# Will this change to a Trainium2 kernel pass its check?

The kernel runs 3 model parts in a row (ditxl, bertb, codegen350) on the 8 cores of one Trainium2 chip. It is written with Tile and Bass and kept as a source tree under src/, which a build step joins into one file. The check builds it, runs it in the instruction-level simulator with the race detector on, and compares the outputs with a reference. The source before the change passes.

## The change

~~~diff
--- a/src/common/sems.py
+++ b/src/common/sems.py
@@ -4,7 +4,7 @@
     "own1 sent2 own2 at_pe at_max at_row at_exp at_pv at_mix"
 ).split()
 DITXL = (
-    "w_q w_v b1_pe b1_dve rows_m rows_1 rows_d co_pe co_dve md_pe md_act md_dve md_h md_ha x_m1 x_m2 sd_st sd_ag "
+    "w_q w_v b1_pe b1_dve rows_m rows_1 rows_d co_pe co_dve md_pe md_act md_dve md_h x_m1 x_m2 sd_st sd_ag "
     "sd_act ln_nm ln_ev ln_tp qk_pe qk_act qk_dve qv_pe qv_act qt_pe qt_act qt_dve own_pe own_dve x_mix0 x_mix1 "
     "op0_pe op0_dve op0_act op1_pe op1_dve op1_act x_h2_00 x_h2_01 x_h2_02 x_h2_10 x_h2_11 x_h2_12 up_pe up_act dn_pe dn_dve x_ff_00 x_ff_01 "
     "x_ff_02 x_ff_10 x_ff_11 x_ff_12 rd_pe rd_dve ro_pe ro_act x_y0_0 x_y0_1"
--- a/src/ditxl/columns.py
+++ b/src/ditxl/columns.py
@@ -6,7 +6,7 @@
     k.pe.wait_ge(s.rows_1, 16)
     ps = k.bank(bank, dt=BF)[:, : c.M1]
     k.pe.transpose(ps, t.d_rows1[:], t.ident[: c.M1, : c.M1]).then_inc(s.b1_pe, 1)
-    k.dve.wait_ge(s.b1_pe, 1)
+    k.dve.wait_ge(s.b1_pe, 2)
     k.dve.tensor_scalar(t.d_b1[:, 9:18], ps[:, 9:18], 1.0, None, ALU.add)
     k.dve.tensor_copy(t.d_b1[:, 0:9], ps[:, 0:9]).then_inc(s.b1_dve, 1)
 def columns(k, bank):
@@ -20,6 +20,6 @@
     t, s = k.t, k.s
     k.dve.wait_ge(s.co_dve, 1)
     k.dve.tensor_copy(t.d_bm[:], t.d_cols[:, 0:36]).then_inc(s.co_dve, 1)
-    k.dve.wait_ge(s.co_dve, 2)
+    k.dve.wait_ge(s.co_dve, 4)
     k.dve.tensor_scalar(t.d_bm[:, 18:27], t.d_cols[:, 18:27], 1.0, None, ALU.add).then_inc(s.co_dve, 1)
 
--- a/src/ditxl/heads.py
+++ b/src/ditxl/heads.py
@@ -9,8 +9,8 @@
     a, s, pe = heads(k), k.s, k.pe
     tile = lambda i: (attn.s_tile(k, a, 0, i), attn.maximum(k, a, 0, i))
     bank = a.o_banks[1]
-    qkv.tokens(k)
     columns.columns(k, 4)
+    qkv.biases(k, 5)
     qkv.turn(k, 0)
     qkv.empty_turn(k, k.act, 0, 0), qkv.empty_turn(k, k.dve, 1, 0)
     qkv.turn(k, 1)
@@ -31,5 +31,5 @@
     attn.second_half(
         k, a, {("T0", 0): lambda: mod.second_sums(k, bank), ("T0", 1): lambda: mod.second_rest(k, bank),
                ("T0", 3): lambda: (columns.second_biases(k), mod.second_rows(k, bank)), ("row1",): lambda: pe.wait_ge(s.md_dve, 9),
-               **{("T1", 2 + i): lambda i=i: mod.second_sum(k, a.o_banks[0], i) for i in range(4)}})
+               })
 
--- a/src/ditxl/ln1.py
+++ b/src/ditxl/ln1.py
@@ -1,7 +1,5 @@
 from src.common.kernel import ALU
-from src.common.warm import warm
 from src.ditxl import config as c
-from src.ditxl.stats import moments, rstd
 def scale(k, j):
     t, s, dve = k.t, k.s, k.dve
     dve.wait_ge(s.sd_act, 2 * (j // 2) + 2)
@@ -23,23 +21,4 @@
     out = t.d_xT[:, :, 128 * j : 128 * j + 128]
     act.wait_ge(s.ln_tp, j + 1)
     act.copy(out, slot).then_inc(s.ln_ev, 1)
-def ln1(k, first, total):
-    moments(k, 0), moments(k, 1)
-    rstd(k, 0)
-    first()
-    moments(k, 2), moments(k, 3)
-    rstd(k, 1)
-    scale(k, 0), scale(k, 1)
-    moments(k, 4), moments(k, 5)
-    for j in range(c.NT):
-        turn(k, j)
-        warm(k, 6, 2)
-        if j >= 2:
-            scale(k, j)
-        empty(k, j)
-        if j == 1:
-            rstd(k, 2)
-        if j == 3:
-            total()
-    warm(k, 6, 6)
 
--- a/src/ditxl/mod.py
+++ b/src/ditxl/mod.py
@@ -34,50 +34,50 @@
     last.then_inc(s.md_pe, 1)
     dve.wait_ge(s.md_pe, pe_at + 1)
     dve.tensor_copy(mine[:], ps[:, :n]).then_inc(s.md_dve, 1)
+def selector(k, bank):
+    t, s, f = k.t, k.s, c.KC
+    k.dve.wait_ge(s.su_pool, IDENT + 1)
+    one = t.ident_f[:f, :f]
+    k.dve.tensor_copy(t.d_sel9[:], one.unsqueeze(1).to_broadcast([f, 8, f])).then_inc(s.b1_dve, 1)
+    k.pe.wait_ge(s.b1_dve, 1)
+    k.pe.matmul(k.bank(bank)[: 8 * f, :f], t.d_sel9[:].rearrange("f r g -> f (r g)"), one, start=True, stop=True).then_inc(s.b1_pe, 1)
+    k.dve.wait_ge(s.b1_pe, 1)
+    k.dve.tensor_copy(t.d_sel[:], k.bank(bank)[: 8 * f, :f]).then_inc(s.b1_dve, 1)
 def rows(k, ps, n, mine, out, pe_at, dve_at):
     t, s, pe, dve = k.t, k.s, k.pe, k.dve
     pe.wait_ge(s.md_dve, dve_at + 1)
-    pe.wait_ge(s.su_pool, IDENT + 1)
-    pe.matmul(ps[:n, :128], mine[:], t.ident_f[:], start=True, stop=True).then_inc(s.md_pe, 1)
+    for a in range(n // c.KC):
+        last = pe.matmul(ps[: c.KC, 128 * a : 128 * a + 128], mine[:, c.KC * a : c.KC * a + c.KC], t.ident_f[:], start=True, stop=True)
+    last.then_inc(s.md_pe, 1)
     dve.wait_ge(s.md_pe, pe_at + 2)
-    dve.tensor_copy(out[:], ps[:n, :128]).then_inc(s.md_dve, 1)
+    dve.tensor_copy(out[:].rearrange("f a n -> f (a n)"), ps[: c.KC, : 128 * (n // c.KC)]).then_inc(s.md_dve, 1)
     k.pool.wait_ge(s.md_dve, dve_at + 2)
-def total(k, bank, n, every, sem, dve_at, senders=range(8)):
+def total(k, bank, n, every, sem, dve_at):
     t, s, pe = k.t, k.s, k.pe
-    if senders[0] == 0:
-        pe.wait_ge(sem, exchange.RECV)
-        pe.wait_ge(s.md_dve, dve_at + 2)
-    for r in senders:
-        last = pe.matmul(k.bank(bank)[:, :n], every[:, r, :], t.ident_f[:n, :n], start=r == 0, stop=r == 7)
-    if senders[-1] == 7:
-        last.then_inc(s.md_pe, 1)
-def first(k, bank):
+    pe.wait_ge(sem, exchange.RECV)
+    pe.wait_ge(s.md_dve, dve_at + 2)
+    pe.wait_ge(s.b1_dve, 2)
+    for a in range(n // c.KC):
+        last = pe.matmul(k.bank(bank)[:, c.KC * a : c.KC * a + c.KC], every[:, a, :], t.d_sel[:], start=True, stop=True)
+    last.then_inc(s.md_pe, 1)
+STACK = "R b a f -> S (R b) a f"
+def first_sums(k, bank):
     t, ps = k.t, k.bank(bank)
     sums(k, ps, t.d_wm1, range(c.M1), "d_wm1")
     rest(k, ps, t.d_wm1b, c.M1, "d_wm1b", t.d_m1, 1)
-    rows(k, ps, c.M1, t.d_m1, t.d_m1r, 1, 3)
-    exchange.gather(k, t.d_m1a[:], t.d_m1r[:], k.s.x_m1, "R b f -> S b R f", k.s.sent_m1)
+def first_rows(k, bank):
+    t = k.t
+    rows(k, k.bank(bank), c.M1, t.d_m1, t.d_m1r, 1, 3)
+    exchange.gather(k, t.d_m1a[:], t.d_m1r[:], k.s.x_m1, STACK, k.s.sent_m1)
 def first_total(k, bank):
     total(k, bank, c.M1, k.t.d_m1a, k.s.x_m1, 3)
 def first_columns(k, bank):
     t, s, dve = k.t, k.s, k.dve
     ps = k.bank(bank)
     dve.wait_ge(s.md_pe, 4)
-    dve.wait_ge(s.b1_dve, 1)
+    dve.wait_ge(s.b1_dve, 3)
+    dve.tensor_add(t.d_sc1[:], ps[:, 9:18], t.d_b1[:, 9:18]).then_inc(s.md_dve, 1)
     dve.tensor_add(t.d_sh1[:], ps[:, 0:9], t.d_b1[:, 0:9]).then_inc(s.md_dve, 1)
-    dve.tensor_add(t.d_sc1[:], ps[:, 9:18], t.d_b1[:, 9:18]).then_inc(s.md_dve, 1)
-def apply_first(k):
-    t, s, dve, act = k.t, k.s, k.dve, k.act
-    dve.wait_ge(s.md_dve, 7)
-    dve.wait_ge(s.ln_ev, c.NT)
-    act.wait_ge(s.md_dve, 7)
-    act.wait_ge(s.ln_ev, c.NT)
-    for j in range(c.KC):
-        sc, sh = t.d_sc1[:, j : j + 1], t.d_sh1[:, j : j + 1]
-        if j % 3 == 2:
-            act.activation(t.d_hT[:, j, :], t.d_xT[:, j, :], ACT.Identity, bias=sh, scale=sc).then_inc(s.md_ha, 1)
-        else:
-            dve.tensor_scalar(t.d_hT[:, j, :], t.d_xT[:, j, :], sc, sh, ALU.mult, ALU.add).then_inc(s.md_h, 1)
 def second_sums(k, bank):
     sums(k, k.bank(bank), k.t.d_wm2, range(c.M2), "d_wm2")
 def second_rest(k, bank):
@@ -85,16 +85,14 @@
 def second_rows(k, bank):
     t = k.t
     rows(k, k.bank(bank), c.M2, t.d_m2, t.d_m2r, 4, 7)
-    exchange.gather(k, t.d_m2a[:], t.d_m2r[:], k.s.x_m2, "R b f -> S b R f", k.s.sent_m2)
-def second_sum(k, bank, i):
-    if i == 0:
-        k.pe.wait_ge(k.s.at_mix, 2)
-    total(k, bank, c.M2, k.t.d_m2a, k.s.x_m2, 7, range(2 * i, 2 * i + 2))
+    exchange.gather(k, t.d_m2a[:], t.d_m2r[:], k.s.x_m2, STACK, k.s.sent_m2)
+def second_total(k, bank):
+    total(k, bank, c.M2, k.t.d_m2a, k.s.x_m2, 7)
 def second_values(k, bank):
     t, s, dve = k.t, k.s, k.dve
     b = t.d_cols
     dve.wait_ge(s.md_pe, 7)
-    dve.wait_ge(s.co_dve, 3)
+    dve.wait_ge(s.co_dve, 5)
     dve.tensor_add(t.d_mod[:].rearrange("p m f -> p (m f)"), k.bank(bank)[:, : c.M2], t.d_bm[:]).then_inc(s.md_dve, 1)
     dve.wait_ge(s.md_dve, 10)
     dve.tensor_mul(t.d_mbo[:], t.d_mod[:, 0, :], b[:, c.B_O : c.B_O + 9]).then_inc(s.md_dve, 1)
--- a/src/ditxl/plan.py
+++ b/src/ditxl/plan.py
@@ -9,9 +9,9 @@
         ("d_rows", [ROWS, 128], BF, "load", "ln1"), ("d_cols", [128, ROWS], F32, "ln1", "cattn"), ("d_bm", [128, M2], F32, "ln1", "attn"),
         ("d_rows1", [M1, 128], BF, "load", "ln1"), ("d_b1", [128, M1], F32, "ln1", "ln1"), ("d_cond", [2, 128], BF, "load", "ln1"), ("d_cc", [128, 2], F32, "ln1", "ln1"),
         ("d_th", [128, 2], F32, "ln1", "ln1"), ("d_half", [128, 2], F32, "ln1", "ln1"), ("d_silu", [128, 2], BF, "ln1", "attn"),
-        ("d_m1", [128, M1], F32, "ln1", "ln1"), ("d_m1r", [M1, 128], F32, "ln1", "ln1"),
-        ("d_sh1", col, F32, "ln1", "qkv"), ("d_sc1", col, F32, "ln1", "qkv"),
-        ("d_m2", [128, M2], F32, "qkv", "attn"), ("d_m2r", [M2, 128], F32, "qkv", "attn"),
+        ("d_m1", [128, M1], F32, "ln1", "ln1"), ("d_m1r", [KC, 2, 128], F32, "ln1", "ln1"), ("d_sel9", [KC, 8, KC], F32, "load", "load"), ("d_sel", [8 * KC, KC], F32, "load", "attn"),
+        ("d_sh1", col, BF, "ln1", "qkv"), ("d_sc1", col, F32, "ln1", "qkv"),
+        ("d_m2", [128, M2], F32, "qkv", "attn"), ("d_m2r", [KC, 4, 128], F32, "qkv", "attn"), ("d_bqk", [128, 4], F32, "qkv", "qkv"), ("d_bv", [1, 144], BF, "qkv", "qkv"),
         ("d_mod", [128, 4, KC], F32, "attn", "cattn"), ("d_mbo", col, F32, "attn", "oproj"), ("d_mbd", col, F32, "attn", "cattn"),
         ("d_st", [128, NT, 3, 6], F32, "ln1", "ln1"), ("d_mv", [128, NT, 2], F32, "ln1", "ln1"), ("d_rs", [128, NT], F32, "ln1", "ln1"),
         ("d_nmax", [128, 2 * NT], BF, "attn", "attn"), ("d_rec", [128, NT, 1], F32, "attn", "attn"),
@@ -20,10 +20,10 @@
     x, at = run(at, ("d_x", [128, NT, D], BF, "load", "ln1"), ("d_xh", [128, 3, D], BF, "ln1", "ln1"))
     p, _ = run(x[0][3], ("d_pT", [128, 2, NT, T], BF, "attn", "attn"))
     qk, _ = run(x[0][3], ("d_qk", [128, NT, 288], BF, "qkv", "qkv"))
-    xt, at = run(at, ("d_xT", [128, KC, T], BF, "ln1", "ln1"), ("d_wm1", [128, 128 * M1], BF, "load", "ln1"), ("d_wm1b", [16, 128 * M1], BF, "load", "ln1"))
+    xt, at = run(at, ("d_xT", [128, KC, T], BF, "ln1", "qkv"), ("d_wm1", [128, 128 * M1], BF, "load", "ln1"), ("d_wm1b", [16, 128 * M1], BF, "load", "ln1"))
     rest, at = run(
         at,
-        ("d_hT", [128, KC, T], BF, "ln1", "qkv"), ("d_wqkv", [128, 3, KC, 144], BF, "load", "qkv"),
+        ("d_ws", [128, 3, KC, 144], BF, "ln1", "qkv"), ("d_wqkv", [128, 3, KC, 144], BF, "load", "qkv"),
         *((f"d_{n}T{h}", [128, T], BF, "load", "attn") for n in "qk" for h in range(2)), ("d_vA", [128, NT, 2, E + 1], BF, "load", "attn"),
     )
     return x + p + qk + xt + rest, at
@@ -39,7 +39,7 @@
         ("d_xb", ch, F32, "attn", f), ("d_mT", ch, BF, f, f), ("d_rb", ch, BF, f, f), ("d_c", ch, BF, f, f),
         ("d_sq", ch, BF, f, f), ("d_rstd", [128, 2, L], F32, f, f), ("d_t", ch, BF, f, f),
     )
-    blocks, _ = run(mid, ("d_m1a", [M1, 8, 128], F32, "load", "ln1"), ("d_m2a", [M2, 8, 128], F32, "load", "attn"))
+    blocks, _ = run(mid, ("d_m1a", [8 * KC, 2, 128], F32, "load", "ln1"), ("d_m2a", [8 * KC, 4, 128], F32, "load", "attn"))
     last, end = run(
         mid,
         ("d_h2", ch, BF, f, "upn"), ("d_out", [L, 2, D], BF, "upn", "cattn"), ("d_r", ch, F32, f, "cattn"), ("d_y", ch, BF, "dnc", "cattn"),
--- a/src/ditxl/qkv.py
+++ b/src/ditxl/qkv.py
@@ -1,7 +1,7 @@
 from src.common.kernel import ACT, ALU
 from src.common.stream import landed
 from src.ditxl import config as c
-TILE_BANK = (6, 7, 0, 1, 2, 3)
+TILE_BANK = (6, 7)
 V_BANK = (4, 5)
 TURN_BANK = ((6, 0), (2, 6))
 def fixed(k):
@@ -13,30 +13,60 @@
         pool.wait_ge(s.su_fix, i)
         pool.memset(out, value).then_inc(s.su_fix, 1)
 FIXED = 8
-def tokens(k):
+def weights(k):
+    t, s, dve = k.t, k.s, k.dve
+    dve.wait_ge(s.md_dve, 6)
+    dve.wait_ge(s.w_q, 16)
+    landed(k, dve, "d_wk")
+    for j in range(c.KC):
+        dve.tensor_scalar(t.d_ws[:, 0:2, j, :], t.d_wqkv[:, 0:2, j, :], t.d_sc1[:, j : j + 1], None, ALU.mult).then_inc(s.md_h, 1)
+def weights_v(k):
+    t, s, dve = k.t, k.s, k.dve
+    dve.wait_ge(s.w_v, 16)
+    for j in range(c.KC):
+        dve.tensor_scalar(t.d_ws[:, 2, j, :], t.d_wqkv[:, 2, j, :], t.d_sc1[:, j : j + 1], None, ALU.mult).then_inc(s.md_h, 1)
+def tokens(k, n):
     t, s, pe = k.t, k.s, k.pe
-    pe.wait_ge(s.w_q, 16)
-    landed(k, pe, "d_wk")
+    engine, done = ((k.act, s.qk_act), (k.dve, s.qk_dve))[n % 2]
+    pe.wait_ge(s.ln_ev, n + 1)
+    if n >= 2:
+        pe.wait_ge(done, n // 2)
+    ps = k.bank(TILE_BANK[n % 2])[:, :288]
     for j in range(c.KC):
-        pe.wait_ge((s.md_h, s.md_h, s.md_ha)[j % 3], (2 * (j // 3) + 1, 2 * (j // 3) + 2, j // 3 + 1)[j % 3])
-        for n in range(c.NT):
-            last = pe.matmul(k.bank(TILE_BANK[n])[:, :288], t.d_hT[:, j, 128 * n : 128 * n + 128], t.d_wqkv[:, 0:2, j, :], start=j == 0, stop=j == c.KC - 1)
-            if j == c.KC - 1:
-                last.then_inc(s.qk_pe, 1)
-    for n in range(c.NT):
-        engine, done = ((k.act, s.qk_act), (k.dve, s.qk_dve))[n % 2]
-        engine.wait_ge(s.qk_pe, n + 1)
-        src = k.bank(TILE_BANK[n])[:, :288]
-        (engine.copy(t.d_qk[:, n, :], src) if engine is k.act else engine.tensor_copy(t.d_qk[:, n, :], src)).then_inc(done, 1)
+        if n == 0:
+            pe.wait_ge(s.md_h, j + 1)
+        last = pe.matmul(ps, t.d_xT[:, j, 128 * n : 128 * n + 128], t.d_ws[:, 0:2, j, :], start=j == 0, stop=j == c.KC - 1)
+    last.then_inc(s.qk_pe, 1)
+    engine.wait_ge(s.qk_pe, n + 1)
+    (engine.copy(t.d_qk[:, n, :], ps) if engine is k.act else engine.tensor_copy(t.d_qk[:, n, :], ps)).then_inc(done, 1)
+def biases(k, bank):
+    t, s, pe, dve = k.t, k.s, k.pe, k.dve
+    ps = k.bank(bank)
+    pe.wait_ge(s.md_dve, 7)
+    pe.wait_ge(s.w_v, 16)
+    for i in range(2):
+        for h in range(2):
+            for j in range(c.KC):
+                at = 2 * i + h
+                pe.matmul(ps[: c.E, at : at + 1], t.d_wqkv[:, i, j, c.E * h : c.E * h + c.E], t.d_sh1[:, j : j + 1], start=j == 0, stop=j == c.KC - 1)
+    for j in range(c.KC):
+        last = pe.matmul(ps[0:1, 8:152], t.d_sh1[:, j : j + 1], t.d_wqkv[:, 2, j, :], start=j == 0, stop=j == c.KC - 1)
+    last.then_inc(s.co_pe, 1)
+    dve.wait_ge(s.co_dve, 1)
+    dve.wait_ge(s.co_pe, 2)
+    dve.tensor_add(t.d_bqk[: c.E, :], ps[: c.E, 0:4], t.d_cols[: c.E, c.B_Q : c.B_Q + 4]).then_inc(s.co_dve, 1)
+    dve.tensor_copy(t.d_bv[:], ps[0:1, 8:152]).then_inc(s.co_dve, 1)
 def v(k, u):
     t, s, pe, act = k.t, k.s, k.pe, k.act
     if u == 0:
-        pe.wait_ge(s.w_v, 16)
+        pe.wait_ge(s.md_h, 2 * c.KC)
+        pe.wait_ge(s.co_dve, 3)
     ps = k.bank(V_BANK[u])
+    pe.matmul(ps[:, :432].rearrange("p (i n) -> p i n", i=3), t.ones[0:1, :], t.d_bv[:].unsqueeze(1).to_broadcast([1, 3, 144]), start=True, stop=False, skip_group_check=True)
     for i in range(3):
         for j in range(c.KC):
             n = 128 * (3 * u + i)
-            last = pe.matmul(ps[:, 144 * i : 144 * i + 144], t.d_hT[:, j, n : n + 128], t.d_wqkv[:, 2, j, :], start=j == 0, stop=j == c.KC - 1)
+            last = pe.matmul(ps[:, 144 * i : 144 * i + 144], t.d_xT[:, j, n : n + 128], t.d_ws[:, 2, j, :], start=False, stop=j == c.KC - 1, skip_group_check=True)
     last.then_inc(s.qv_pe, 1)
     act.wait_ge(s.qv_pe, u + 1)
     act.copy(t.d_vA[:, 3 * u : 3 * u + 3, :, : c.E], ps[:, :432].rearrange("p (i h e) -> p i h e", i=3, h=2)).then_inc(s.qv_act, 1)
@@ -55,9 +85,9 @@
 def empty_turn(k, engine, i, h):
     t, s = k.t, k.s
     out = ((t.d_qT0, t.d_qT1), (t.d_kT0, t.d_kT1))[i][h][: c.E, :]
-    at = (c.B_Q, c.B_K)[i] + h
-    ps, bias = k.bank(TURN_BANK[h][i], 2)[: c.E, : c.T], t.d_cols[: c.E, at : at + 1]
-    engine.wait_ge(s.co_dve, 1)
+    at = 2 * i + h
+    ps, bias = k.bank(TURN_BANK[h][i], 2)[: c.E, : c.T], t.d_bqk[: c.E, at : at + 1]
+    engine.wait_ge(s.co_dve, 2)
     engine.wait_ge(s.su_fix, FIXED)
     engine.wait_ge(s.qt_pe, 2 * h + i + 1)
     if engine is k.act:
--- a/src/plan.py
+++ b/src/plan.py
@@ -15,8 +15,7 @@
 EARLY, MIDDLE_AT = d.early(EARLY_AT)
 D_FF, b_ff_at = d.ff(EARLY_AT)
 B_FF, c_wup_at = b.ff(b_ff_at)
-C_WUP, k0_at = c.wup(c_wup_at)
-K0, k0_end = c.key(k0_at, 0, "oproj")
+C_WUP, early_end = c.wup(c_wup_at)
 V3, _ = c.values(EARLY_AT, "bqkv", 3)
 C_RECEIVED, received_end = c.received(EARLY_AT + 9216)
 MIDDLE, ROWS_AT = d.middle(MIDDLE_AT)
@@ -36,11 +35,12 @@
 C_WDN, at = c.wdn(at)
 C_ACTS, c_acts_end = c.acts(at)
 K2, k3_at = c.key(k2_at, 2, "load")
-K3, end = c.key(k3_at, 3, "load")
+K3, k0_at = c.key(k3_at, 3, "load")
+K0, end = c.key(k0_at, 0, "load")
 PLAN = CONST + D_COLS + B_COLS + C_CONSTS + EARLY + D_FF + B_FF + C_WDN + C_WUP + V3 + C_RECEIVED + MIDDLE + V12 + B_ROWS + B_OVER_UP + V0
 PLAN += ROWS + B_ACTS + C_WO + B_FIRST + D_MOD2 + C_WQKV + C_ACTS + K0 + K1 + K2 + K3
 FREE = END - BASE - end
-assert received_end <= EARLY_AT + 2 * 6912 and k0_end <= MIDDLE_AT and over_wo_end <= ff_at and over_up_end <= ff_at + 10368
+assert received_end <= EARLY_AT + 2 * 6912 and early_end <= MIDDLE_AT and over_wo_end <= ff_at and over_up_end <= ff_at + 10368
 assert c_acts_end <= k2_at and acts_end <= FIRST_AT, (c_acts_end - k2_at, acts_end - FIRST_AT)
 assert FREE >= 0, FREE
 LOADED = {"late_f": {"c_wdn", "c_wo"}, "late_v": {"c_v0", "c_v1", "c_v2", "c_v3"}}
--- a/src/schedule.py
+++ b/src/schedule.py
@@ -13,29 +13,47 @@
 from src.plan import FIRST, LOADED, SECOND, SUM
 from src.common import exchange, setup
 from src.common.warm import warm
-from src.ditxl import columns, down, heads, ln1, load, mod, oproj, out, own, qkv, up
+from src.ditxl import columns, down, heads, ln1, load, mod, oproj, out, own, qkv, stats, up
 BF, ACT = mybir.dt.bfloat16, mybir.ActivationFunctionType
-def first_vectors(k):
-    mod.silu(k)
-    load.short_rows(k)
-    columns.first_biases(k, 6)
-    mod.first(k, 7)
-    load.late_rows(k), load.rows(k), bload.rows(k), gload.rows(k)
 def start(k):
     k.act.preload_act_table_set("exp_and_others")
     setup.constants(k)
     load.early(k)
     qkv.fixed(k)
-    mod.cond(k, 7)
+    mod.cond(k, 7), mod.selector(k, 6)
     k.act.preload_act_table_set("natural_log_exp_and_others")
-    ln1.ln1(k, lambda: first_vectors(k), lambda: mod.first_total(k, 7))
-    mod.first_columns(k, 7)
-    mod.apply_first(k)
+    mod.silu(k)
+    stats.moments(k, 0), stats.moments(k, 1), stats.rstd(k, 0)
+    load.short_rows(k)
+    columns.first_biases(k, 6)
+    stats.moments(k, 2)
+    mod.first_sums(k, 7)
+    ln1.scale(k, 0), ln1.scale(k, 1)
+    mod.first_rows(k, 7)
+    load.late_rows(k), load.rows(k), bload.rows(k), gload.rows(k)
+    for j in range(2):
+        ln1.turn(k, j), ln1.empty(k, j)
+    stats.moments(k, 3), stats.rstd(k, 1)
+    stats.moments(k, 4)
+    ln1.scale(k, 2), ln1.scale(k, 3)
+    ln1.turn(k, 2), ln1.empty(k, 2)
+    stats.moments(k, 5), stats.rstd(k, 2)
+    ln1.turn(k, 3), ln1.empty(k, 3)
+    mod.first_total(k, 7), mod.first_columns(k, 7)
+    qkv.weights(k)
+    ln1.scale(k, 4), ln1.scale(k, 5)
+    qkv.tokens(k, 0)
+    ln1.turn(k, 4), ln1.empty(k, 4)
+    qkv.tokens(k, 1)
+    ln1.turn(k, 5), ln1.empty(k, 5)
+    for n in range(2, 6):
+        qkv.tokens(k, n)
+    qkv.weights_v(k)
 def ditxl(k):
     heads.run(k)
     oproj.send_mix(k)
     own.own_rows(k, 6)
-    mod.second_values(k, 4)
+    mod.second_total(k, 4), mod.second_values(k, 4)
     own.residual(k, 6)
     oproj.turn(k, 0), oproj.project(k, 0)
     bqkv.columns(k, 7)
~~~

## Review

The change removes several names, adds tiles and moves waits. Which waits and increments on md_pe, md_dve and b1_dve stand in the unchanged parts of src/ditxl/mod.py, next to the changed functions?

~~~text
$ cat -n src/ditxl/mod.py | sed -n '1,80p'
1	from src.common import exchange
2	from src.common.kernel import ACT, ALU, BF
3	from src.common.setup import IDENT
4	from src.common.stream import landed
5	from src.ditxl import config as c
6	def cond(k, bank):
7	    t, s = k.t, k.s
8	    k.pe.wait_ge(s.su_pool, IDENT)
9	    k.pe.wait_ge(s.rows_m, 32)
10	    ps = k.bank(bank, dt=BF)[:, :2]
11	    k.pe.transpose(ps, t.d_cond[:], t.ident[:2, :2]).then_inc(s.md_pe, 1)
12	    k.dve.wait_ge(s.md_pe, 1)
13	    k.dve.tensor_copy(t.d_cc[:], ps).then_inc(s.md_dve, 1)
14	    k.act.wait_ge(s.md_dve, 1)
15	    k.act.activation(t.d_th[:], t.d_cc[:], ACT.Tanh, scale=0.5).then_inc(s.md_act, 1)
16	    k.dve.wait_ge(s.md_dve, 1)
17	    k.dve.tensor_scalar(t.d_half[:], t.d_cc[:], 0.5, None, ALU.mult).then_inc(s.md_dve, 1)
18	def silu(k):
19	    t, s = k.t, k.s
20	    k.dve.wait_ge(s.md_dve, 2)
21	    k.dve.wait_ge(s.md_act, 1)
22	    k.dve.scalar_tensor_tensor(t.d_silu[:], t.d_th[:], 1.0, t.d_half[:], ALU.add, ALU.mult).then_inc(s.md_dve, 1)
23	def sums(k, ps, w, blocks, load):
24	    t, s, pe = k.t, k.s, k.pe
25	    landed(k, pe, load)
26	    pe.wait_ge(s.md_dve, 3)
27	    for b in blocks:
28	        pe.matmul(ps[:, b : b + 1], w[:, 128 * b : 128 * b + 128], t.d_silu[:, 0:1], start=b == 0, stop=False, skip_group_check=True)
29	def rest(k, ps, w, n, load, mine, pe_at):
30	    t, s, pe, dve = k.t, k.s, k.pe, k.dve
31	    landed(k, pe, load)
32	    for b in range(n):
33	        last = pe.matmul(ps[:, b : b + 1], w[:, 128 * b : 128 * b + 128], t.d_silu[:16, 1:2], start=False, stop=True, skip_group_check=True)
34	    last.then_inc(s.md_pe, 1)
35	    dve.wait_ge(s.md_pe, pe_at + 1)
36	    dve.tensor_copy(mine[:], ps[:, :n]).then_inc(s.md_dve, 1)
37	def rows(k, ps, n, mine, out, pe_at, dve_at):
38	    t, s, pe, dve = k.t, k.s, k.pe, k.dve
39	    pe.wait_ge(s.md_dve, dve_at + 1)
40	    pe.wait_ge(s.su_pool, IDENT + 1)
41	    pe.matmul(ps[:n, :128], mine[:], t.ident_f[:], start=True, stop=True).then_inc(s.md_pe, 1)
42	    dve.wait_ge(s.md_pe, pe_at + 2)
43	    dve.tensor_copy(out[:], ps[:n, :128]).then_inc(s.md_dve, 1)
44	    k.pool.wait_ge(s.md_dve, dve_at + 2)
45	def total(k, bank, n, every, sem, dve_at, senders=range(8)):
46	    t, s, pe = k.t, k.s, k.pe
47	    if senders[0] == 0:
48	        pe.wait_ge(sem, exchange.RECV)
49	        pe.wait_ge(s.md_dve, dve_at + 2)
50	    for r in senders:
51	        last = pe.matmul(k.bank(bank)[:, :n], every[:, r, :], t.ident_f[:n, :n], start=r == 0, stop=r == 7)
52	    if senders[-1] == 7:
53	        last.then_inc(s.md_pe, 1)
54	def first(k, bank):
55	    t, ps = k.t, k.bank(bank)
56	    sums(k, ps, t.d_wm1, range(c.M1), "d_wm1")
57	    rest(k, ps, t.d_wm1b, c.M1, "d_wm1b", t.d_m1, 1)
58	    rows(k, ps, c.M1, t.d_m1, t.d_m1r, 1, 3)
59	    exchange.gather(k, t.d_m1a[:], t.d_m1r[:], k.s.x_m1, "R b f -> S b R f", k.s.sent_m1)
60	def first_total(k, bank):
61	    total(k, bank, c.M1, k.t.d_m1a, k.s.x_m1, 3)
62	def first_columns(k, bank):
63	    t, s, dve = k.t, k.s, k.dve
64	    ps = k.bank(bank)
65	    dve.wait_ge(s.md_pe, 4)
66	    dve.wait_ge(s.b1_dve, 1)
67	    dve.tensor_add(t.d_sh1[:], ps[:, 0:9], t.d_b1[:, 0:9]).then_inc(s.md_dve, 1)
68	    dve.tensor_add(t.d_sc1[:], ps[:, 9:18], t.d_b1[:, 9:18]).then_inc(s.md_dve, 1)
69	def apply_first(k):
70	    t, s, dve, act = k.t, k.s, k.dve, k.act
71	    dve.wait_ge(s.md_dve, 7)
72	    dve.wait_ge(s.ln_ev, c.NT)
73	    act.wait_ge(s.md_dve, 7)
74	    act.wait_ge(s.ln_ev, c.NT)
75	    for j in range(c.KC):
76	        sc, sh = t.d_sc1[:, j : j + 1], t.d_sh1[:, j : j + 1]
77	        if j % 3 == 2:
78	            act.activation(t.d_hT[:, j, :], t.d_xT[:, j, :], ACT.Identity, bias=sh, scale=sc).then_inc(s.md_ha, 1)
79	        else:
80	            dve.tensor_scalar(t.d_hT[:, j, :], t.d_xT[:, j, :], sc, sh, ALU.mult, ALU.add).then_inc(s.md_h, 1)
~~~

src/ditxl/mod.py showed the md_pe and md_dve chain; cond uses bank 7, and src/schedule.py places own_rows(k, 6) before second_values(k, 4). Open hazards: bank 6 between selector and first_biases, bank 4 without the at_mix wait, b1_dve and co_dve counts. What does columns.py make the PE wait for before bank 6 is rewritten?

~~~text
$ cat -n src/ditxl/columns.py | sed -n '1,24p'
1	from src.common.kernel import ALU, BF
2	from src.ditxl import config as c
3	from src.ditxl.load import ROW_DMAS
4	def first_biases(k, bank):
5	    t, s = k.t, k.s
6	    k.pe.wait_ge(s.rows_1, 16)
7	    ps = k.bank(bank, dt=BF)[:, : c.M1]
8	    k.pe.transpose(ps, t.d_rows1[:], t.ident[: c.M1, : c.M1]).then_inc(s.b1_pe, 1)
9	    k.dve.wait_ge(s.b1_pe, 1)
10	    k.dve.tensor_scalar(t.d_b1[:, 9:18], ps[:, 9:18], 1.0, None, ALU.add)
11	    k.dve.tensor_copy(t.d_b1[:, 0:9], ps[:, 0:9]).then_inc(s.b1_dve, 1)
12	def columns(k, bank):
13	    t, s = k.t, k.s
14	    k.pe.wait_ge(s.rows_d, 16 * ROW_DMAS)
15	    ps = k.bank(bank, dt=BF)[:, : c.ROWS]
16	    k.pe.transpose(ps, t.d_rows[:], t.ident[: c.ROWS, : c.ROWS]).then_inc(s.co_pe, 1)
17	    k.dve.wait_ge(s.co_pe, 1)
18	    k.dve.tensor_copy(t.d_cols[:], ps).then_inc(s.co_dve, 1)
19	def second_biases(k):
20	    t, s = k.t, k.s
21	    k.dve.wait_ge(s.co_dve, 1)
22	    k.dve.tensor_copy(t.d_bm[:], t.d_cols[:, 0:36]).then_inc(s.co_dve, 1)
23	    k.dve.wait_ge(s.co_dve, 2)
24	    k.dve.tensor_scalar(t.d_bm[:, 18:27], t.d_cols[:, 18:27], 1.0, None, ALU.add).then_inc(s.co_dve, 1)
~~~

src/ditxl/columns.py lines 6 to 8 show the PE waiting for rows_1 at 16 and for no b1_dve value before it writes bank 6, while the new selector copy reads bank 6 on the vector engine. Which engine issues the rows_1 load, and after which waits, so that it may or may not follow that copy?

~~~text
$ cat -n src/ditxl/load.py | sed -n '1,52p'
1	from src.common import exchange
2	from src.common.stream import issue, issue_by_rank, landed, parts
3	from src.ditxl import config as c
4	def early(k):
5	    t, act, g = k.t, k.act, lambda n: k.ins["ditxl_" + n]
6	    act.wait_ge(k.s.su_pool, 1)
7	    act.dma_start(t.d_cond[0:1, :], g("cond")[:, 0:128]).then_inc(k.s.rows_m, 16)
8	    act.dma_start(t.d_cond[1:2, :16], g("cond")[:, 128:144]).then_inc(k.s.rows_m, 16)
9	    act.dma_start(t.d_rows1[:], g("b_mod")[0 : 2 * c.D].rearrange("(n p) -> n p", p=128)).then_inc(k.s.rows_1, 16)
10	def short_rows(k):
11	    t, g = k.t, lambda n: k.ins["ditxl_" + n].rearrange("(k p) n -> p k n", p=128)
12	    landed(k, k.act, "d_x3")
13	    k.act.dma_start(t.d_wqkv[:, 0], g("w_q")).then_inc(k.s.w_q, 16)
14	def late_rows(k):
15	    g = k.ins["ditxl_w_v"].rearrange("(k p) n -> p k n", p=128)
16	    k.pool.wait_ge(k.s.sent_m1, exchange.SENT)
17	    k.pool.dma_start(k.t.d_wqkv[:, 2], g).then_inc(k.s.w_v, 16)
18	def rows(k):
19	    t, pool, g = k.t, k.pool, lambda n: k.ins["ditxl_" + n]
20	    pool.wait_ge(k.s.su_pool, 2)
21	    r = t.d_rows
22	    whole = lambda at, v, n: pool.dma_start(r[at : at + n, :], v.rearrange("(n p) -> n p", p=128)).then_inc(k.s.rows_d, 16)
23	    for i, n in ((c.B_Q, "q"), (c.B_K, "k")):
24	        pool.dma_start(r[i : i + 2, : c.E], g("b_" + n).rearrange("(h e) -> h e", e=c.E)).then_inc(k.s.rows_d, 16)
25	    whole(c.B_MOD, g("b_mod")[2 * c.D :], 36)
26	    whole(c.B_V, g("b_v"), 9)
27	    whole(c.B_O, g("b_o"), 9)
28	    whole(c.B_DOWN, g("b_down"), 9)
29	    whole(c.B_UP, g("b_up")[0:512], 4)
30	    pool.dma_start(r[c.B_UP + 4 : c.B_UP + 5, :64], g("b_up")[512:576].rearrange("(n p) -> n p", p=64)).then_inc(k.s.rows_d, 16)
31	ROW_DMAS = 8
32	def first(k):
33	    t, g = k.t, lambda n: k.ins["ditxl_" + n]
34	    x, wm, one = g("x").rearrange("(p j) d -> p j d", j=c.NT), g("w_mod"), 128 * c.M1
35	    tile = lambda j: issue(k, f"d_x{j}", (t.d_x[:, j, :], x[:, j, :]))
36	    tile(0), tile(1)
37	    issue(k, "d_wm1", (t.d_wm1[:], wm[0:128, :one]))
38	    issue(k, "d_wm1b", (t.d_wm1b[:], wm[128:144, :one]))
39	    for j in range(2, c.NT):
40	        tile(j)
41	    k.sp.wait_ge(k.s.sent_m1, exchange.SENT)
42	    issue(k, "d_wk", (t.d_wqkv[:, 1], g("w_k").rearrange("(k p) n -> p k n", p=128)))
43	def second(k):
44	    t, g = k.t, lambda n: k.ins["ditxl_" + n]
45	    kp = lambda w: w.rearrange("(k p) n -> p k n", p=128)
46	    wm, one, wdn = g("w_mod"), 128 * c.M1, kp(g("w_down")[0:512, :])
47	    xr = g("x").rearrange("(h r l) d -> r h l d", h=2, r=8)
48	    issue(k, "d_wm2", (t.d_wm2[:], wm[0:128, one:]), (t.d_wm2b[:], wm[128:144, one:]))
49	    issue(k, "d_wo", *parts(t.d_wo, kp(g("w_o")), 2))
50	    issue_by_rank(k, "d_xo", k.s.rows_1, 16, 2, lambda r: [(t.d_xo[c.L * h : c.L * (h + 1), :], xr[r, h]) for h in range(2)])
51	    issue(k, "d_wup", *parts(t.d_wup, kp(g("w_up")), 3))
52	    issue(k, "d_wdn", *parts(t.d_wdn[:, :4, :], wdn, 2), (t.d_wdn[:64, 4, :], g("w_down")[512:576, :]))
~~~

src/ditxl/load.py lines 6 to 9 show the scalar engine issuing the rows_1 load in early, after su_pool 1 alone, so it does not follow the vector engine's selector copy. The bank 6 hazard stays open on the PE queue. Do moments or rstd in src/ditxl/stats.py put any wait on the PE between selector and first_biases?

~~~text
$ cat -n src/ditxl/stats.py | sed -n '1,19p'
1	from src.common.kernel import ACT
2	from src.common.setup import IDENT
3	from src.common.stream import landed
4	def moments(k, j):
5	    t, s, dve = k.t, k.s, k.dve
6	    landed(k, dve, f"d_x{j}")
7	    for b in range(3):
8	        dve.bn_stats(t.d_st[:, j, b, :], t.d_x[:, j, 384 * b : 384 * b + 384]).then_inc(s.sd_st, 1)
9	    dve.wait_ge(s.sd_st, 3 * j + 3)
10	    dve.bn_aggr(t.d_mv[:, j, :], t.d_st[:, j, :, :]).then_inc(s.sd_ag, 1)
11	def rstd(k, p):
12	    t, s, act = k.t, k.s, k.act
13	    out = t.d_rs[:, 2 * p : 2 * p + 2]
14	    if p == 0:
15	        act.wait_ge(s.su_pool, IDENT + 3)
16	    act.wait_ge(s.sd_ag, 2 * p + 2)
17	    act.activation(out, t.d_mv[:, 2 * p : 2 * p + 2, 1], ACT.Ln, bias=t.eps6[:]).then_inc(s.sd_act, 1)
18	    act.wait_ge(s.sd_act, 2 * p + 1)
19	    act.activation(out, out, ACT.Exp, scale=-0.5).then_inc(s.sd_act, 1)
~~~

src/ditxl/stats.py lines 4 to 19 put no wait on the PE; they use the vector and scalar engines. Bank 6 thus hangs on what bank() returns and on who waits on b1_dve or b1_pe. Which lines of src/ name b1_dve, b1_pe, co_dve, co_pe, md_h, md_ha, rows_1 or d_hT?

~~~text
$ grep -rnE 'b1_dve|b1_pe|co_dve|co_pe|md_h\b|md_ha|rows_1|d_hT|def bank' src
src/ditxl/plan.py:26:        ("d_hT", [128, KC, T], BF, "ln1", "qkv"), ("d_wqkv", [128, 3, KC, 144], BF, "load", "qkv"),
src/ditxl/columns.py:6:    k.pe.wait_ge(s.rows_1, 16)
src/ditxl/columns.py:8:    k.pe.transpose(ps, t.d_rows1[:], t.ident[: c.M1, : c.M1]).then_inc(s.b1_pe, 1)
src/ditxl/columns.py:9:    k.dve.wait_ge(s.b1_pe, 1)
src/ditxl/columns.py:11:    k.dve.tensor_copy(t.d_b1[:, 0:9], ps[:, 0:9]).then_inc(s.b1_dve, 1)
src/ditxl/columns.py:16:    k.pe.transpose(ps, t.d_rows[:], t.ident[: c.ROWS, : c.ROWS]).then_inc(s.co_pe, 1)
src/ditxl/columns.py:17:    k.dve.wait_ge(s.co_pe, 1)
src/ditxl/columns.py:18:    k.dve.tensor_copy(t.d_cols[:], ps).then_inc(s.co_dve, 1)
src/ditxl/columns.py:21:    k.dve.wait_ge(s.co_dve, 1)
src/ditxl/columns.py:22:    k.dve.tensor_copy(t.d_bm[:], t.d_cols[:, 0:36]).then_inc(s.co_dve, 1)
src/ditxl/columns.py:23:    k.dve.wait_ge(s.co_dve, 2)
src/ditxl/columns.py:24:    k.dve.tensor_scalar(t.d_bm[:, 18:27], t.d_cols[:, 18:27], 1.0, None, ALU.add).then_inc(s.co_dve, 1)
src/ditxl/mod.py:66:    dve.wait_ge(s.b1_dve, 1)
src/ditxl/mod.py:78:            act.activation(t.d_hT[:, j, :], t.d_xT[:, j, :], ACT.Identity, bias=sh, scale=sc).then_inc(s.md_ha, 1)
src/ditxl/mod.py:80:            dve.tensor_scalar(t.d_hT[:, j, :], t.d_xT[:, j, :], sc, sh, ALU.mult, ALU.add).then_inc(s.md_h, 1)
src/ditxl/mod.py:97:    dve.wait_ge(s.co_dve, 3)
src/ditxl/load.py:9:    act.dma_start(t.d_rows1[:], g("b_mod")[0 : 2 * c.D].rearrange("(n p) -> n p", p=128)).then_inc(k.s.rows_1, 16)
src/ditxl/load.py:50:    issue_by_rank(k, "d_xo", k.s.rows_1, 16, 2, lambda r: [(t.d_xo[c.L * h : c.L * (h + 1), :], xr[r, h]) for h in range(2)])
src/ditxl/qkv.py:21:        pe.wait_ge((s.md_h, s.md_h, s.md_ha)[j % 3], (2 * (j // 3) + 1, 2 * (j // 3) + 2, j // 3 + 1)[j % 3])
src/ditxl/qkv.py:23:            last = pe.matmul(k.bank(TILE_BANK[n])[:, :288], t.d_hT[:, j, 128 * n : 128 * n + 128], t.d_wqkv[:, 0:2, j, :], start=j == 0, stop=j == c.KC - 1)
src/ditxl/qkv.py:39:            last = pe.matmul(ps[:, 144 * i : 144 * i + 144], t.d_hT[:, j, n : n + 128], t.d_wqkv[:, 2, j, :], start=j == 0, stop=j == c.KC - 1)
src/ditxl/qkv.py:60:    engine.wait_ge(s.co_dve, 1)
src/ditxl/heads.py:24:    pe.wait_ge(s.co_dve, 1)
src/common/sems.py:7:    "w_q w_v b1_pe b1_dve rows_m rows_1 rows_d co_pe co_dve md_pe md_act md_dve md_h md_ha x_m1 x_m2 sd_st sd_ag "
src/common/kernel.py:17:    def bank(self, b, n=1, dt=F32):
~~~

The list shows no src/ line besides columns.py 9 and mod.py 66 that waits on b1_pe or b1_dve before the change, heads.py line 24 waiting on co_dve, and kernel.py line 17 defining bank. What bytes of PSUM does bank(6) return for F32 and for BF?

~~~text
$ cat -n src/common/kernel.py | sed -n '1,19p'
1	from types import SimpleNamespace
2	from concourse import mybir
3	from src.common.arena import BANK, place_all
4	from src.common.stream import NAMES as STREAM
5	BF, F32 = mybir.dt.bfloat16, mybir.dt.float32
6	ALU, ACT, AX = mybir.AluOpType, mybir.ActivationFunctionType, mybir.AxisListType
7	class Kernel:
8	    def __init__(self, tc, ins, outs, sems, plan, psum):
9	        nc = tc.nc
10	        self.tc, self.nc, self.ins, self.outs = tc, nc, ins, outs
11	        self.pe, self.act, self.dve, self.pool, self.sp = nc.tensor, nc.scalar, nc.vector, nc.gpsimd, nc.sync
12	        self.s = SimpleNamespace(**{n: tc.alloc_semaphore(n) for n in sems})
13	        self.t = place_all(nc, plan)
14	        self.psum = psum
15	        self.ring = [getattr(self.s, n) for n in STREAM]
16	        self.issued, self.counts, self.landed = 0, [0] * len(STREAM), {}
17	    def bank(self, b, n=1, dt=F32):
18	        v = self.psum[:, b * BANK : (b + n) * BANK]
19	        return v if dt == F32 else v.bitcast(dt)
~~~

bank(6) is the same PSUM span for F32 and BF by kernel.py lines 17 to 19, so selector and the bias transpose share bytes 0 to 35 of bank 6. Which library files hold the simulator's race detector?

~~~text
$ grep -rnE '[Rr]ace.?detect|data race|semaphore race|SemaphoreRace|DataRace' lib/concourse
(library or docs, not printed)
~~~

The search named lib/concourse/race_detector.pyi (lines 2 and 42) and simulator files, without the PSUM rule itself. Hazard so far: bank 6 has no PE wait for the selector copy. What does lib/concourse/race_detector.pyi say of PSUM accesses?

~~~text
$ cat -n lib/concourse/race_detector.pyi | sed -n '1,80p'
(library or docs, not printed)
~~~

race_detector.pyi has a PSUM bank conflict class: unordered accesses by two engines to one bank within one 32-partition quadrant count, and it is a kind of race condition. Which banks does heads.run use, and what covers bank 4 now that the at_mix wait of second_sum is gone?

~~~text
$ cat -n src/ditxl/heads.py | sed -n '1,34p'
1	from src.common import attn
2	from src.ditxl import config as c
3	from src.ditxl import columns, mod, qkv
4	def heads(k):
5	    t = k.t
6	    zero = dict(pe=0, max=0, row=0, exp=0, pv=0, mix=0)
7	    return attn.Heads(c.NT, c.E, c.AUG, c.SCALE, (0, 2, 6), (4, 5), (t.d_qT0, t.d_qT1), (t.d_kT0, t.d_kT1), t.d_vA, t.d_pT, t.d_nmax, t.d_rec, t.d_mix, zero)
8	def run(k):
9	    a, s, pe = heads(k), k.s, k.pe
10	    tile = lambda i: (attn.s_tile(k, a, 0, i), attn.maximum(k, a, 0, i))
11	    bank = a.o_banks[1]
12	    qkv.tokens(k)
13	    columns.columns(k, 4)
14	    qkv.turn(k, 0)
15	    qkv.empty_turn(k, k.act, 0, 0), qkv.empty_turn(k, k.dve, 1, 0)
16	    qkv.turn(k, 1)
17	    qkv.empty_turn(k, k.act, 0, 1), qkv.empty_turn(k, k.act, 1, 1)
18	    pe.wait_ge(s.qt_dve, 1)
19	    tile(0)
20	    pe.wait_ge(s.qt_act, 2)
21	    tile(1)
22	    pe.wait_ge(s.qt_act, 3)
23	    tile(2)
24	    pe.wait_ge(s.co_dve, 1)
25	    qkv.v(k, 0)
26	    tile(3), tile(4), tile(5)
27	    qkv.v(k, 1)
28	    attn.row(k, a, 0, 0)
29	    attn.empty_row(k, a, 0, 0, k.act)
30	    pe.wait_ge(s.qv_act, 2)
31	    attn.second_half(
32	        k, a, {("T0", 0): lambda: mod.second_sums(k, bank), ("T0", 1): lambda: mod.second_rest(k, bank),
33	               ("T0", 3): lambda: (columns.second_biases(k), mod.second_rows(k, bank)), ("row1",): lambda: pe.wait_ge(s.md_dve, 9),
34	               **{("T1", 2 + i): lambda i=i: mod.second_sum(k, a.o_banks[0], i) for i in range(4)}})
~~~

heads.py line 7 sets o_banks to (4, 5), so second_total(k, 4) writes the bank that the attention outputs use, and second_rows uses bank 5 until md_dve 9. Which waits does own_rows put on the PE ahead of second_total, and do they follow the reads of bank 4?

~~~text
$ cat -n src/ditxl/own.py | sed -n '1,18p'
1	from src.common.kernel import ALU, BF
2	from src.common.stream import landed
3	from src.ditxl import config as c
4	def own_rows(k, bank):
5	    t, s, pe = k.t, k.s, k.pe
6	    pe.wait_ge(s.at_mix, 4)
7	    landed(k, pe, "d_xo")
8	    ps = k.bank(bank, dt=BF)[:, : c.KC * 2 * c.L].rearrange("p (f h l) -> p f h l", h=2, l=c.L)
9	    for f in range(c.KC):
10	        last = pe.transpose(ps[:, f].rearrange("p h l -> p (h l)"), t.d_xo[:, 128 * f : 128 * f + 128], t.ident[: 2 * c.L, : 2 * c.L])
11	    last.then_inc(s.own_pe, 1)
12	def residual(k, bank):
13	    t, s, dve = k.t, k.s, k.dve
14	    ps = k.bank(bank, dt=BF)[:, : c.KC * 2 * c.L].rearrange("p (f h l) -> p f h l", h=2, l=c.L)
15	    dve.wait_ge(s.md_dve, 12)
16	    dve.wait_ge(s.own_pe, 1)
17	    for u, h in enumerate(c.HALVES):
18	        dve.tensor_tensor(t.d_xb[:, u], ps[:, :, h, :], t.d_mbo[:].unsqueeze(2).to_broadcast([128, c.KC, c.L]), ALU.add).then_inc(s.own_dve, 1)
~~~

The attention's side of bank 4 is in src/common/attn.py. Which engine reads the o_banks, with which at_mix increments, and what does the PE wait for there?

~~~text
$ cat -n src/common/attn.py | sed -n '56,128p'
56	    done = engine.copy(out, ps) if engine is k.act else engine.tensor_copy(out, ps)
57	    done.then_inc(k.s.at_row, 1)
58	def seen(a, r):
59	    more = a.n > 4
60	    return r + 1 + more * ((r >= a.n) + (r >= 3 * a.n + 1))
61	def t_tile(k, a, h, i):
62	    s, pe, n, b = k.s, k.pe, a.n, a.b
63	    if i == 0:
64	        pe.wait_ge(s.at_row, b["row"] + (h + 1) * (1 + (n > 4)))
65	    if h == 0:
66	        pe.wait_ge(s.at_max, b["max"] + n + i)
67	    elif i == 1:
68	        pe.wait_ge(s.at_exp, b["exp"] + n)
69	    elif i >= 3:
70	        pe.wait_ge(s.at_exp, b["exp"] + n + i - 2)
71	    r = n + 2 + 2 * i if h == 0 else 3 * n + 2 + i
72	    ps = slot(k, a, r)
73	    for x, w in spans(a):
74	        last = pe.matmul(ps[:, x : x + w], a.kT[h][:, 128 * i : 128 * i + 128], a.qT[h][:, x : x + w], start=True, stop=True)
75	    last.then_inc(s.at_pe, 1)
76	def exp(k, a, h, i):
77	    s, act, n = k.s, k.act, a.n
78	    r = n + 2 + 2 * i if h == 0 else 3 * n + 2 + i
79	    act.wait_ge(s.at_pe, a.b["pe"] + seen(a, r))
80	    act.activation(a.pT[:, h, i, :], slot(k, a, r)[:, : 128 * n], ACT.Exp, scale=a.scale).then_inc(s.at_exp, 1)
81	def pv(k, a, h, i):
82	    s, pe, n = k.s, k.pe, a.n
83	    pe.wait_ge(s.at_exp, a.b["exp"] + h * n + i + 1)
84	    w = a.e + 1
85	    o = k.bank(a.o_banks[h])
86	    for j in range(n):
87	        last = pe.matmul(o[:, w * j : w * j + w], a.pT[:, h, i, 128 * j : 128 * j + 128], a.vA[:, i, h, :w], start=i == 0 and j == 0, stop=i == n - 1, skip_group_check=True)
88	    if i == n - 1:
89	        last.then_inc(s.at_pv, 1)
90	def finish(k, a, h):
91	    s, dve, n, w = k.s, k.dve, a.n, a.e + 1
92	    o = k.bank(a.o_banks[h])[:, : n * w].rearrange("p (j w) -> p j w", w=w)
93	    dve.wait_ge(s.at_pv, a.b["pv"] + h + 1)
94	    if h == 1:
95	        dve.wait_ge(s.at_mix, a.b["mix"] + 2)
96	    dve.reciprocal(a.rec[:], o[:, :, a.e : a.e + 1]).then_inc(s.at_mix, 1)
97	    dve.wait_ge(s.at_mix, a.b["mix"] + 2 * h + 1)
98	    dve.tensor_mul(a.mix[:, :, a.e * h : a.e * h + a.e], o[:, :, : a.e], a.rec[:].to_broadcast([128, n, a.e])).then_inc(s.at_mix, 1)
99	def second_half(k, a, hooks):
100	    n = a.n
101	    at = lambda *p: p in hooks and hooks[p]()
102	    row(k, a, 0, 1)
103	    empty_row(k, a, 0, 1, k.act)
104	    for i in range(n):
105	        s_tile(k, a, 1, i)
106	        maximum(k, a, 1, i)
107	        t_tile(k, a, 0, i)
108	        exp(k, a, 0, i)
109	        at("T0", i)
110	        if i:
111	            pv(k, a, 0, i - 1)
112	    at("row1")
113	    row(k, a, 1, 0)
114	    empty_row(k, a, 1, 0, k.dve)
115	    pv(k, a, 0, n - 1)
116	    row(k, a, 1, 1)
117	    empty_row(k, a, 1, 1, k.dve)
118	    at("row")
119	    for i in range(n):
120	        t_tile(k, a, 1, i)
121	        exp(k, a, 1, i)
122	        at("T1", i)
123	        if i:
124	            pv(k, a, 1, i - 1)
125	        else:
126	            finish(k, a, 0)
127	    pv(k, a, 1, n - 1)
128	    finish(k, a, 1)
~~~

own.py line 6 waits for at_mix 4 and attn.py lines 90 to 98 make those increments after the reads of banks 4 and 5, so second_total is covered. Bank 4 and the counts come out closed; bank 6 between selector and first_biases stays open. Does the run report that pair, or something else?

## Verdict

1. The change folds the scale into d_ws, sends stacked rows, and adds selector(k, 6) before first_biases(k, 6).
2. Bank 4: the at_mix wait of second_sum is gone, but own.py line 6 waits for at_mix 4, incremented after the reads in attn.py lines 96 to 98. Bank 4 is closed.
3. Counts: co_dve runs 1 columns, 2 and 3 biases, 4 and 5 second_biases; b1_dve reaches 2 in selector and 3 in first_biases. The counts are closed.
4. Bank 6: selector's last instruction on the vector engine copies bank 6 to d_sel and raises b1_dve to 2. The next PE instruction, the transpose at columns.py line 8, writes the same bytes. Its one wait is rows_1 16, from a load the scalar engine issues at load.py line 9 after su_pool 1. stats.py and short_rows put nothing on the PE. The PE waits for b1_dve 2 later, in first_total. Before the change bank 6 had no earlier reader here. race_detector.pyi lines 44 to 49 make such a pair a race. This weighs most and fires: data race.

Forecast: data race.

## The check

~~~text
tile_stack_ditxl_bertb_codegen350.py: 43 modules, 1936 lines
E   concourse.bass_interp.WorkerRaceCondition: Worker process crashed during simulation: 1 (exit code 1), 2 (exit code 1), 3 (exit code 1), 4 (exit code 1), 5 (exit code 1), 6 (exit code 1), 7 (exit code 1), 8 (exit code 1)
E   Worker 1 raised bass_rust.PsumBankConflict: PSUM bank conflict (core 0): DVE READ(banks) and the earlier PE WRITE(banks) both use PSUM bank 6, partitions 0-31, and nothing orders them: the earlier instruction is PE instruction #3 and engine DVE is only synchronized with PE instructions through #2. Two engines may not access one 2048-byte PSUM bank within the same 32-partition quadrant at the same time, reads included and whether or not their bytes overlap (here partitions 0-127 on PE and 0-71 on DVE): the bank is one single-ported RAM per partition and the hardware does not arbitrate. On trn2 the NEFF runs to completion and NRT reports TRAINIUM_NC_ERROR_TYPE_PSUM_COLLISION (NRT_EXEC_COMPLETED_WITH_ERR, code 1004), a colliding read can return corrupted data and a colliding Activation or DVE write is mostly dropped; measured for every pairing of a PE write, an Activation read or write and a DVE read or write in one block, clean across quadrants and across banks. Order the two with a semaphore wait, or put them on different banks. (neuron-cc's scheduler fences such pairs, in a pass 
E   Prior Instruction I-1577 :  PE Matmult wait:S[rows_1]>=16 out=[dt.bfloat16@banks_set+6144:[[8192, 128], [1, 18]]] in=[dt.bfloat16@timed_kernel/ident_94_set:[[128, 18], [1, 18]], dt.bfloat16@timed_kernel/d_rows1_102_set:[[128, 18], [1, 128]]] start_tensor_calc=True stop_tensor_calc=True is_transpose=True tile_size=(32, 128) tile_position=(0, 0)  update:S[b1_pe]++1 layer=timed_kernel
E   Current Instruction I-1552 : DVE TensorCopy wait:S[b1_pe]>=1 out=[dt.float32@timed_kernel/d_sel_112_set:[[9, 72], [1, 9]]] in=[dt.float32@banks_set+3072:[[4096, 72], [1, 9]]]  update:S[b1_dve]++1 layer=timed_kernel
E   Prior WRITE AP: PhysicalAccessPattern(ap=[[8192, 128], [1, 18]], offset=6144, dtype=dt.bfloat16, dynamic_ap_info=None, memref='banks', memsetref='banks_set', shape_register=None, bass_ap=None)
E   Current READ AP: PhysicalAccessPattern(ap=[[4096, 72], [1, 9]], offset=3072, dtype=dt.float32, dynamic_ap_info=None, memref='banks', memsetref='banks_set', shape_register=None, bass_ap=None)
E   Prior Instruction Traceback:
E     File "test_sim_stack_ditxl_bertb_codegen350.py", line 1161, in test_tile_stack_ditxl_bertb_codegen350
E       _rtest()
E     File "test_sim_stack_ditxl_bertb_codegen350.py", line 867, in test_tile_stack_ditxl_bertb_codegen350
E       _ret = tile_stack_ditxl_bertb_codegen350_kernel(tc, ins, outs)
E     File "src/main.py:29, in tile_stack_ditxl_bertb_codegen350_kernel
E       schedule__program(k)
E     File "src/schedule.py:174, in schedule__program
E       schedule__start(k)
E     File "src/schedule.py:28, in schedule__start
E       ditxl_columns__first_biases(k, 6)
E     File "src/ditxl/columns.py:8, in ditxl_columns__first_biases
E       k.pe.transpose(ps, t.d_rows1[:], t.ident[: ditxl_config__M1, : ditxl_config__M1]).then_inc(s.b1_pe, 1)
E   Current Instruction Traceback:
E     File "test_sim_stack_ditxl_bertb_codegen350.py", line 1161, in test_tile_stack_ditxl_bertb_codegen350
E       _rtest()
E     File "test_sim_stack_ditxl_bertb_codegen350.py", line 867, in test_tile_stack_ditxl_bertb_codegen350
E       _ret = tile_stack_ditxl_bertb_codegen350_kernel(tc, ins, outs)
E     File "src/main.py:29, in tile_stack_ditxl_bertb_codegen350_kernel
E       schedule__program(k)
E     File "src/schedule.py:174, in schedule__program
E       schedule__start(k)
E     File "src/schedule.py:23, in schedule__start
E       ditxl_mod__cond(k, 7), ditxl_mod__selector(k, 6)
E     File "src/ditxl/mod.py:45, in ditxl_mod__selector
E       k.dve.tensor_copy(t.d_sel[:], k.bank(bank)[: 8 * f, :f]).then_inc(s.b1_dve, 1)
E   (The other workers' errors are in this exception's `raised`, and on stderr.)
1 failed
~~~

## Finding the cause

The run reported the bank 6 pair: worker 1 (core 0) has the transpose at columns.py line 8 unordered against the selector copy at mod.py line 45. The patch adds the missing PE wait for b1_dve 2. Does the kernel pass once the transpose follows that copy?

The message names a PSUM bank conflict on bank 6, partitions 0-31: the vector engine's read by the copy to d_sel (src/ditxl/mod.py line 45, wait b1_pe 1) and the PE write by the transpose in first_biases (src/ditxl/columns.py line 8, wait rows_1 16). The PE runs the selector matmul, raises b1_pe to 1, and goes straight on to the transpose, since rows_1 comes from a load issued in early and does not follow the copy. The copy is synchronized with the PE only through instruction #2, and the transpose is #3. The change set this off by placing selector(k, 6) before first_biases(k, 6) on one bank with no PE wait for the copy, which raises b1_dve to 2.

~~~diff
--- a/src/ditxl/columns.py
+++ b/src/ditxl/columns.py
@@ -4,6 +4,7 @@
 def first_biases(k, bank):
     t, s = k.t, k.s
     k.pe.wait_ge(s.rows_1, 16)
+    k.pe.wait_ge(s.b1_dve, 2)
     ps = k.bank(bank, dt=BF)[:, : c.M1]
     k.pe.transpose(ps, t.d_rows1[:], t.ident[: c.M1, : c.M1]).then_inc(s.b1_pe, 1)
     k.dve.wait_ge(s.b1_pe, 2)
~~~

The bank 6 conflict should go, because the transpose then follows the selector copy. No cycle arises: the copy waits for the selector matmul, which stands ahead of the transpose on the PE. The check likely passes, since the other hazards were closed on the lines read.

~~~text
tile_stack_ditxl_bertb_codegen350.py: 43 modules, 1937 lines
Relative error of output 0 in the simulator: 2.536e-03
Relative error of output 1 in the simulator: 5.822e-03
Relative error of output 2 in the simulator: 7.348e-03
1 passed
~~~

## Why

The change puts mod.selector(k, 6) ahead of columns.first_biases(k, 6). In src/ditxl/mod.py, selector's matmul writes bank 6 and raises b1_pe to 1; the vector engine then copies bank 6 to d_sel and raises b1_dve to 2. In src/ditxl/columns.py the PE's transpose into bank 6 waited for rows_1 at 16 alone, and that load, issued in early (src/ditxl/load.py), does not wait for the copy. The failing run reported PsumBankConflict for this transpose and this copy. A PE wait for b1_dve at 2 was the sole edit, and the next run passed, which isolates the missing order. Here the transpose with the rows_1 wait alone held while no selector copy read bank 6, failed once that copy did, and held again when the PE also waited for the copy's increment.

Read before the verdict: src/ditxl/mod.py:1-80, src/ditxl/columns.py:1-24, src/ditxl/load.py:1-52, src/ditxl/stats.py:1-19, src/common/kernel.py:1-19, lib/concourse/race_detector.pyi:1-80, src/ditxl/heads.py:1-34, src/ditxl/own.py:1-18, src/common/attn.py:56-128.
